# Will this change to a Trainium2 kernel pass its check?

The kernel runs 3 model parts in a row (lintf, moonenc, read2) on the 8 cores of one Trainium2 chip. It is written with Tile and Bass and kept as a source tree under src/, which a build step joins into one file. The check builds it, runs it in the instruction-level simulator with the race detector on, and compares the outputs with a reference. The source before the change passes.

## The change

~~~diff
--- a/src/lintf/program.py
+++ b/src/lintf/program.py
@@ -42,17 +42,15 @@
     mix.turned(K, lambda count: spin(5, 1))
     merge.residual(K)
     merge.columns(K)
-    spin(5, 2)
+    spin(5, 5)
     merge.sums(K)
-    spin(5, 5)
+    spin(5, 8)
     merge.normed(K)
     merge.turned(K)
     merge.spread(K)
     moonenc.prepare(K)
     K.act.preload_act_table(AF.Gelu_apprx_tanh)
-    fill.window(K, WINDOWS[0])
-    spin(4, 2)
-    fill.wait_all(K, K.pe, WINDOWS[0].stop)
+    spin(4, 16)
     mlp.up(K, 0)
     mlp.up(K, 1)
     for i in (0, 1):
@@ -69,7 +67,7 @@
     K.act.preload_act_table(AF.Exp)
     mlp.bias(K)
     mlp.total(K, 0)
-    fill.window(K, WINDOWS[1])
+    fill.window(K, WINDOWS[0])
     for p in (1, 2, 3):
         mlp.total(K, p)
     mlp.result(K)
--- a/src/moonenc/plan.py
+++ b/src/moonenc/plan.py
@@ -40,4 +40,5 @@
         self.land_qkv = [tc.alloc_semaphore(f"m_land_qkv{l}", fresh=True) for l in range(2)]
         self.land_qkv0, self.land_qkv1 = self.land_qkv
         self.land_mix = [tc.alloc_semaphore(f"m_land_mix{l}", fresh=True) for l in range(2)]
+        self.land_mix0, self.land_mix1 = self.land_mix
 
--- a/src/moonenc/program.py
+++ b/src/moonenc/program.py
@@ -18,17 +18,17 @@
     K.pool.sem_inc(T.vec, 1)
     for e in (K.pe, K.act, K.dve):
         e.wait_ge(T.vec, 6)
-    fill.wait_all(K, K.pe, WINDOWS[1].stop)
+    fill.wait_all(K, K.pe, WINDOWS[0].stop)
     for l in range(2):
         K.dve.wait_ge(K.lm.y if l == 0 else T.dvC, 1 if l == 0 else C.DV_C)
         normed.rows(K, M.x0 if l == 0 else M.x[:], T.dvA, T.poA, l * C.PO_A, l * C.DV_A)
         if l == 0:
             late.window(K, LC.LATE_WINDOWS[0])
         else:
-            fill.window(K, WINDOWS[2])
-            spin(4, 1)
+            fill.window(K, WINDOWS[1])
+            spin(4, 3)
         normed.turned(K, M.hT, C.GAIN + 2 * l, 0, T.peA, T.acA, T.dvA, l * C.PE_A, l * C.AC_A, l * C.DV_A)
-        spin(4, 1)
+        spin(4, 2)
         project.sums(K, l)
         project.turn_by_position(K, l)
         if l == 0:
@@ -36,8 +36,8 @@
             late.send(K, 0)
             late.wait_all(K, K.pe, LC.LATE_WINDOWS[1].stop)
         else:
-            fill.window(K, WINDOWS[3])
-            fill.wait_all(K, K.pe, WINDOWS[3].stop)
+            fill.window(K, WINDOWS[2])
+            fill.wait_all(K, K.pe, WINDOWS[2].stop)
         attend.run(K, l)
         if l == 0:
             late.window(K, LC.LATE_WINDOWS[2])
@@ -45,6 +45,7 @@
             late.send(K, 1)
             late.wait_all(K, K.pe, 12)
         else:
+            fill.window(K, WINDOWS[3])
             late.total(K, 1)
             mlp.merge(K, l, lambda: (fill.window(K, WINDOWS[4]), K.pe.wait_ge(K.lm.y, 3)))
             fill.wait_all(K, K.pe, WINDOWS[4].stop)
--- a/src/order.py
+++ b/src/order.py
@@ -6,11 +6,13 @@
 )
 OWN = ("l.xo", "m.cos", "m.sin")
 REST = (
-    "m.wq0", "m.wk0", "m.wv0", "m.wo0",
-    ("lm", "land_mix", 16), "r.tab0", ("lm", "land_h3", 16), "m.up0", "m.b_up0", "m.dn0", "r.tab1", ("lm", "land_p3", 16), "r.tab2",
-    ("mm", "land_qkv0", 16), "m.wq1", "m.wk1", "m.wv1", "r.tab3",
-    ("mm", "peC", 2), "m.wo1", ("mm", "peC", 7), "m.up1", "m.b_up1", ("mm", "peC", 8), "m.dn1",
-    ("mm", "land_qkv1", 16), "r.tab4", "r.tab5", "r.gate", "r.up", "r.wd", "r.g_m", "r.g_out",
+    ("lm", "land_mix", 16), ("lm", "sent", 2 * 16), "m.up0", "m.b_up0",
+    ("lm", "land_h3", 16), ("lm", "sent", 6 * 16), "m.wq0", "m.wk0", "m.wv0", "m.wo0", "r.tab0",
+    ("lm", "land_p3", 16), ("lm", "sent", 10 * 16), "m.dn0",
+    ("mm", "land_qkv0", 16), ("mm", "sent", 16), "r.tab1", "m.wq1", "m.wk1", "m.wv1",
+    ("mm", "land_mix0", 16), ("mm", "sent", 2 * 16), "r.tab2", ("mm", "peC", 2), "m.wo1", ("mm", "peC", 7), "m.up1", "m.b_up1",
+    ("mm", "peC", 8), "m.dn1", ("mm", "land_qkv1", 16), ("mm", "sent", 3 * 16), "r.tab3", "r.tab4",
+    ("mm", "land_mix1", 16), ("mm", "sent", 4 * 16), "r.tab5", "r.gate", "r.up", "r.wd", "r.g_m", "r.g_out",
 )
 N = {name: n for n, name in enumerate(EARLY + FIRST + OWN + tuple(x for x in REST if isinstance(x, str)))}
 
--- a/src/read2/config.py
+++ b/src/read2/config.py
@@ -2,12 +2,13 @@
 KB, KP = 6, 96
 GROUPS, TILES = 6, 8
 HALF = 288
-SLOT = (2, 1, 3, 0, 4, 5)
+SLOT = (1, 2, 3, 0, 4, 5)
 _WINDOWS = (
-    ((5, "dve"), (6, "dve"), (5, "dve"), (6, "dve")), ((5, "act"), (6, "dve"), (5, "act")),
-    ((5, "act"), (7, "act")), ((5, "act"), (7, "dve"), (6, "dve"), (5, "act"), (7, "dve")), ((5, "act"), (7, "act")),
-    ((5, "act"), (7, "act"), (6, "act"), (5, "dve"), (7, "dve"), (6, "dve")), ((6, "act"), (7, "dve")),
-    ((6, "act"), (7, "dve"), (6, "act"), (7, "dve"), (6, "act"), (7, "dve")),
+    ((5, "act"), (6, "dve"), (5, "act")),
+    ((5, "act"), (7, "act")), ((5, "act"), (7, "dve"), (6, "dve"), (5, "act"), (7, "dve"), (6, "act")), ((4, "act"),),
+    ((5, "act"), (7, "act"), (6, "act")),
+    ((5, "act"), (7, "act"), (6, "act"), (5, "dve"), (7, "dve"), (6, "dve")), ((6, "act"), (7, "dve"), (6, "act"), (7, "dve")),
+    ((6, "act"), (7, "dve"), (6, "act"), (7, "dve"), (6, "act")),
 )
 FILL = sum(_WINDOWS, ())
 _ENDS = [sum(map(len, _WINDOWS[: n + 1])) for n in range(len(_WINDOWS))]
~~~

## Review

The change moves fill windows, weight order in REST and the SLOT tuple. Which files make up src/, so that the users of these names can be found?

~~~text
$ wc -l src/*
    1 src/NAME
  206 src/build.py
   24 src/common/arena.py
    7 src/common/banks.py
   31 src/common/consts.py
    6 src/common/exchange.py
   13 src/common/gaps.py
   10 src/common/mm.py
    9 src/common/names.py
   13 src/common/norm.py
    5 src/common/softmax.py
   13 src/common/stream.py
   12 src/common/vectors.py
    6 src/common/warm.py
   12 src/lintf/config.py
   39 src/lintf/late.py
   30 src/lintf/loads.py
   80 src/lintf/merge.py
   84 src/lintf/mix.py
   73 src/lintf/mlp.py
   70 src/lintf/norm1.py
   50 src/lintf/plan.py
   75 src/lintf/program.py
   69 src/lintf/project.py
   12 src/main.py
  102 src/moonenc/attend.py
   11 src/moonenc/config.py
   21 src/moonenc/loads.py
   66 src/moonenc/mlp.py
   35 src/moonenc/normed.py
   42 src/moonenc/plan.py
   52 src/moonenc/program.py
   43 src/moonenc/project.py
   15 src/order.py
   43 src/read2/combine.py
   14 src/read2/config.py
   38 src/read2/fill.py
   16 src/read2/loads.py
   97 src/read2/mlp.py
   58 src/read2/plan.py
   16 src/read2/program.py
  106 src/read2/readout.py
   77 src/schedule.py
 1802 total
~~~

The listing shows 1802 lines, with fill.py, plan.py and config.py of read2 holding the fill machinery. What do the fill functions window, wait_all and their semaphores do, line by line?

~~~text
$ cat -n src/read2/fill.py | sed -n '1,38p'
1	from src.common import banks, gaps, mm
2	from src.common.names import AF, P
3	from src.common.stream import RING
4	from src.read2 import config as C
5	from src.order import N
6	def wait_all(K, engine, units):
7	    gaps.wait_all(engine, K.rm.fd, K.rm.fa, C.FILL, units)
8	def turns(K, units):
9	    pe, R = K.pe, K.r
10	    for u in units:
11	        g, b = (u // 4, u % 4) if u < 24 else (u - 24, 4)
12	        gaps.wait_bank(pe, K.rm.fd, K.rm.fa, C.FILL, u)
13	        load = N[f"r.tab{g}"]
14	        pe.wait_ge(K.ring[load % RING], 16 * (load // RING + 1))
15	        out = banks.half(K.pairs, C.FILL[u][0])
16	        if b < 4:
17	            pairs = [(out[:, t * P : (t + 1) * P], R.tab[:, g * C.TILES + t, b * P : (b + 1) * P]) for t in range(C.TILES)]
18	        else:
19	            pairs = [(out[64 * (t // 4) : 64 * (t // 4) + 64, (t % 4) * P : (t % 4 + 1) * P], R.tab[:, g * C.TILES + t, 512:]) for t in range(C.TILES)]
20	        mm.turn(pe, K.c.ident, pairs).then_inc(K.rm.fp, 1)
21	def out(K, units, engine):
22	    R = K.r
23	    for u in units:
24	        if C.FILL[u][1] != engine:
25	            continue
26	        g, b = (u // 4, u % 4) if u < 24 else (u - 24, 4)
27	        src = banks.half(K.pairs, C.FILL[u][0])
28	        dst, src = (R.tabT[:, C.SLOT[g], b, :], src) if b < 4 else (R.tab4[:, g, :], src[:, :512])
29	        if engine == "dve":
30	            K.dve.wait_ge(K.rm.fp, u + 1)
31	            K.dve.tensor_copy(dst, src).then_inc(K.rm.fd, 1)
32	        else:
33	            K.act.wait_ge(K.rm.fp, u + 1)
34	            K.act.activation(dst, src, AF.Copy).then_inc(K.rm.fa, 1)
35	def window(K, units):
36	    turns(K, units)
37	    out(K, units, "act")
38	    out(K, units, "dve")
~~~

In the listing, plan.py of read2 has 58 lines. Where does read2/plan.py place the tables and the memory indexed by SLOT?

~~~text
$ cat -n src/read2/plan.py | sed -n '1,58p'
1	from src.common.arena import ZONES, Zone
2	from src.common.names import BF, F32, P
3	from src.read2.config import D, GROUPS, HID, KB, KP, OWN, TILES
4	class Plan:
5	    READOUT = ("stA", "pkA", "finA", "h2T", "pr", "pT", "o", "pack", "raw", "nm", "al", "gs", "stat", "cf", "cs", "small", "wide", "mixer", "fin")
6	    def __init__(self, nc, y):
7	        z = Zone(nc, "read", "r")
8	        self.gu = z.put("gu", [KP, KB, 2 * HID], BF)
9	        self.wd = z.put("wd", [KP, 2, D], BF)
10	        self.gain = z.put("gain", [OWN, 2, D], BF)
11	        self.h1A = z.put("h1A", [P, D], BF)
12	        self.ptA = z.put("ptA", [P, D], BF)
13	        self.h2A = z.put("h2A", [P, D], BF)
14	        self.stA = z.put("stA", [OWN, 8, 2], F32)
15	        self.tab = Zone(nc, "table", "r").put("tab", [P, GROUPS * TILES, D], BF)
16	        span = sum(ZONES[n][1] for n in ("mlp", "qkv", "x", "norm"))
17	        self.tabT = Zone(nc, "mlp", "r", span=span).put("tabT", [P, GROUPS, 4, 1024], BF)
18	        z = Zone(nc, "wo", "r")
19	        self.tab4 = z.put("tab4", [P, GROUPS, 512], BF)
20	        self.pkA = z.put("pkA", [P, D], BF)
21	        self.finA = z.put("finA", [P, D], BF)
22	        self.y = y[:OWN]
23	        z = Zone(nc, "turnw", "r")
24	        self.h1 = z.put("h1", [OWN, D], BF)
25	        self.hT = z.put("hT", [KP, KB, P], BF)
26	        self.th = z.put("th", [P, HID], F32)
27	        self.hid = z.put("hid", [P, HID], BF)
28	        self.hidT = z.put("hidT", [KP, 2, P], BF)
29	        self.part = z.put("part", [P, D], BF)
30	        self.h2 = z.put("h2", [OWN, D], BF)
31	        self.h2T = z.put("h2T", [P, 5, P], BF)
32	        self.pr = z.put("pr", [P, 2, 1024], BF)
33	        self.pT = z.put("pT", [P, 2, TILES, P], BF)
34	        self.o = z.put("o", [P, 2, D // 2], F32)
35	        self.pack = z.put("pack", [P, D], BF)
36	        self.st = z.put("st", [OWN, 2, 6], F32)
37	        self.mv = z.put("mv", [OWN, 2], F32)
38	        self.ms = z.put("ms", [OWN, 1], F32)
39	        self.rstd = z.put("rstd", [OWN, 1], F32)
40	        self.raw = z.put("raw", [P, 8], F32)
41	        self.nm = z.put("nm", [P, 8], F32)
42	        self.al = z.put("al", [P, 8], F32)
43	        self.gs = z.put("gs", [P, 8], F32)
44	        self.stat = z.put("stat", [P, 2], F32)
45	        self.cf = z.put("cf", [OWN, 8], F32)
46	        self.cs = z.put("cs", [OWN, 8], F32)
47	        self.small = z.put("small", [OWN, 8], F32)
48	        self.wide = z.put("wide", [OWN, 8, OWN], BF)
49	        self.mixer = z.put("mixer", [P, OWN], BF)
50	        self.fin = z.put("fin", [OWN, D], BF)
51	NAMES = ("pe", "ac", "dv", "po", "fp", "fd", "fa", "sc", "mx", "ex", "tn", "ev", "va", "acc", "peC", "acC", "dvC", "sent")
52	LANDS = ("h1", "pt", "h2", "st", "pk", "fin", "y0", "y1")
53	class Marks:
54	    def __init__(self, tc):
55	        for n in NAMES:
56	            setattr(self, n, tc.alloc_semaphore("r_" + n))
57	        for n in LANDS:
58	            setattr(self, "land_" + n, tc.alloc_semaphore("r_land_" + n, fresh=True))
~~~

Plan.tabT in read2/plan.py spans the zones mlp, qkv, x and norm from line 17, so SLOT decides which live bytes a fill writes. Where do ZONES and Zone place these, with sizes?

~~~text
$ cat -n src/common/arena.py | sed -n '1,24p'
1	ZONES = {}
2	BASE = 16512
3	def _lay(sizes):
4	    at = BASE
5	    for name, size in sizes:
6	        ZONES[name] = (at, size)
7	        at += size
8	_lay([("const", 6656), ("turnw", 37440), ("table", 55296), ("read", 13120),
9	      ("wo", 16384), ("mlp", 16384), ("qkv", 8192), ("x", 12288), ("norm", 12288), ("hid", 6144), ("keep", 28256)])
10	END = max(a + n for a, n in ZONES.values())
11	class Zone:
12	    def __init__(self, nc, zone, layer, span=None):
13	        self.nc, self.layer, (self.start, self.size) = nc, layer, ZONES[zone]
14	        self.size = span or self.size
15	        self.at = 0
16	    def put(self, name, shape, dtype, at=None):
17	        at = self.at if at is None else at
18	        n = 1
19	        for d in shape[1:]:
20	            n *= d
21	        n *= 4 if "32" in str(dtype) else 2
22	        assert at % 32 == 0 and at + n <= self.size, (name, at, n, self.size)
23	        self.at = at + (n + 31) // 32 * 32
24	        return self.nc.alloc_sbuf_tensor_at(f"{self.layer}_{name}", list(shape), dtype, offset=self.start + at)
~~~

Plan in read2/plan.py uses zones mlp, qkv, x, norm, wo, turnw and table, among others. Which tensors does lintf/plan.py put in those zones, and which semaphores does it allocate?

~~~text
$ cat -n src/lintf/plan.py | sed -n '1,50p'
1	from src.common.arena import Zone
2	from src.common.names import BF, F32, P
3	class Plan:
4	    def __init__(self, nc):
5	        def zone(name):
6	            return Zone(nc, name, "l")
7	        self.x = zone("x").put("x", [P, 6, 1024], BF)
8	        self.xh = zone("hid").put("xh", [P, 3, 1024], BF)
9	        self.hT = zone("norm").put("hT", [P, 8, 768], BF)
10	        z = zone("qkv")
11	        self.wq, self.wk, self.wv = (z.put(n, [P, 8, P], BF) for n in ("wq", "wk", "wv"))
12	        self.wo = zone("wo").put("wo", [P, 8, 1024], BF)
13	        z = zone("mlp")
14	        self.wd = z.put("wd", [P, 4, 1024], BF)
15	        self.wu = z.put("wu", [P, 8, 512], BF)
16	        self.h2A = zone("x").put("h2A", [P, 6144], BF)
17	        self.got = zone("norm").put("got", [P, 6, 1024], BF)
18	        self.hid = zone("hid").put("hid", [P, 4, 768], BF)
19	        self.part = zone("wo").put("part", [P, 6, 1024], BF)
20	        z = zone("keep")
21	        self.qT = z.put("qT", [P, 768], BF)
22	        self.kT = z.put("kT", [P, 768], BF)
23	        self.e = z.put("e", [P, 2, 384], F32)
24	        self.xh2 = z.put("xh2", [96, 1024], BF, at=3072)
25	        z.at = 6144
26	        self.ktok = z.put("ktok", [P, 5, P], BF)
27	        self.va = z.put("va", [P, 6, 2, 65], BF)
28	        self.A = z.put("A", [P, 2, 6, P], BF)
29	        self.state = z.put("state", [P, 5, 130], BF)
30	        self.mix = z.put("mix", [P, 6, P], BF)
31	        self.mixT = z.put("mixT", [P, 8, 6, 16], BF)
32	        self.mixA = z.put("mixA", [P, 8, 96], BF)
33	        self.xo = z.put("xo", [96, 1024], BF)
34	        self.h2 = z.put("h2", [P, 6, 8, 16], BF)
35	        z.at = 21696
36	        self.x2 = z.put("x2", [96, 1024], F32)
37	        self.y = z.put("y", [96, 1024], BF)
38	        self.st = z.put("st", [P, 2, 2, 6], F32)
39	        self.mv = z.put("mv", [P, 6, 2], F32)
40	        self.rstd = z.put("rstd", [P, 6], F32)
41	        self.nmr = z.put("nmr", [P, 3], F32)
42	        self.den = z.put("den", [P, 6, 2], F32)
43	NAMES = ("pe1", "ac1", "dv1", "po1", "pe2", "ac2", "dv2", "pe3", "ac3", "dv3", "po3", "up", "hid", "dn", "pd", "pa", "sm", "bp", "bd", "ba", "bs", "y", "ready", "sent")
44	LANDS = ("mix", "h0", "h1", "h2", "h3", "p0", "p1", "p2", "p3", "b0", "b1")
45	class Marks:
46	    def __init__(self, tc):
47	        for n in NAMES:
48	            setattr(self, n, tc.alloc_semaphore("l_" + n, fresh=n == "ready"))
49	        for n in LANDS:
50	            setattr(self, "land_" + n, tc.alloc_semaphore("l_land_" + n, fresh=True))
~~~

REST in src/order.py mixes weight names with waits such as the pair of lm and land_mix. How does src/schedule.py issue the entries of REST, and on which queue?

~~~text
$ cat -n src/schedule.py | sed -n '1,77p'
1	from types import SimpleNamespace
2	from src import order
3	from src.common import banks, exchange, stream
4	from src.common.consts import Consts
5	from src.common.names import AF, BF
6	from src.lintf import loads as lintf_loads
7	from src.lintf import program as lintf
8	from src.lintf.plan import Marks as LintfMarks
9	from src.lintf.plan import Plan as LintfPlan
10	from src.moonenc import loads as moonenc_loads
11	from src.moonenc import program as moonenc
12	from src.moonenc.plan import Marks as MoonencMarks
13	from src.moonenc.plan import Plan as MoonencPlan
14	from src.read2 import fill
15	from src.read2 import loads as read2_loads
16	from src.read2 import program as read2
17	from src.read2.config import FILL
18	from src.read2.plan import Marks as Read2Marks
19	from src.read2.plan import Plan as Read2Plan
20	def setup(tc, ins):
21	    nc = tc.nc
22	    K = SimpleNamespace(tc=tc, nc=nc, pe=nc.tensor, act=nc.scalar, dve=nc.vector, pool=nc.gpsimd, sp=nc.sync)
23	    K.pairs, K.ring, K.c = banks.place(nc), stream.ring(tc), Consts(nc)
24	    K.made, K.vec, K.end, K.end2, K.gone, K.gone2 = (tc.alloc_semaphore(n) for n in ("made", "vec", "end", "end2", "gone", "gone2"))
25	    K.l, K.lm = LintfPlan(nc), LintfMarks(tc)
26	    K.m, K.mm = MoonencPlan(nc, K.l.y), MoonencMarks(tc)
27	    K.r, K.rm = Read2Plan(nc, K.m.y), Read2Marks(tc)
28	    K.ins = {n: {k[len(n) + 1 :]: v for k, v in ins.items() if k.startswith(n + "_")} for n in ("lintf", "moonenc", "read2")}
29	    return K
30	def weights(K):
31	    loads = lintf_loads.loads(K.l, K.c, K.ins["lintf"]) | moonenc_loads.loads(K.m, K.c, K.ins["moonenc"]) | read2_loads.loads(K.r, K.ins["read2"])
32	    stream.run(K.act, K, order.EARLY, order.N, loads)
33	    stream.run(K.sp, K, order.FIRST, order.N, loads)
34	    pid = K.sp.partition_id()
35	    loads |= lintf_loads.own(K.l, K.ins["lintf"], pid) | moonenc_loads.own(K.c, K.ins["moonenc"], pid)
36	    stream.run(K.sp, K, order.OWN + order.REST, order.N, loads)
37	def spread_results(K, y0, y1):
38	    K.pool.wait_ge(K.rm.land_h2, 16)
39	    exchange.gather(K.pool, y0[:, :, :], K.l.y[:], K.rm.land_y0, K.rm.sent, "R p f -> S R p f")
40	    exchange.gather(K.pool, y1[:, :, :], K.m.y[:], K.rm.land_y1, K.rm.sent, "R p f -> S R p f")
41	    K.sp.wait_ge(K.rm.land_y0, 16)
42	    K.sp.wait_ge(K.rm.land_y1, 16)
43	    K.sp.sem_inc(K.gone, 1)
44	def placed(K):
45	    own = [getattr(K.r, n) for n in K.r.READOUT]
46	    found = []
47	    for plan in (K.c, K.l, K.m, K.r):
48	        for v in vars(plan).values():
49	            found += v if isinstance(v, list) else list(v.values()) if isinstance(v, dict) else [v]
50	    found = [t for t in found if hasattr(t, "alloc_name") and all(t is not o for o in own)]
51	    both = [K.c.ident, K.r.h2A, K.r.tab, K.r.tabT, K.r.tab4, *K.pairs]
52	    return [t[:] for t in found + K.pairs], [t[:] for t in own + both if t is not K.r.finA]
53	def run(tc, ins, outs):
54	    K = setup(tc, ins)
55	    nc = tc.nc
56	    y = [nc.dram_tensor(f"y{n}_all", [8, 96, width], BF) for n, width in ((0, 1024), (1, 416))]
57	    layers, readout_only = placed(K)
58	    with tc.tile_critical(name="layers", done={(K.end, 1): layers, (K.gone, 1): [t[:, :, :] for t in y]}):
59	        K.act.preload_act_table(AF.Exp)
60	        weights(K)
61	        lintf.run(K)
62	        moonenc.run(K)
63	        read2.enter(K)
64	        spread_results(K, *y)
65	        fill.wait_all(K, K.pool, len(FILL))
66	        K.pool.sem_inc(K.end, 1)
67	    for n in range(2):
68	        nc.sync.dma_start(outs[n].rearrange("(i s r) c -> s i r c", s=8, r=16), y[n][:, :, :].rearrange("s (i r) c -> s i r c", r=16))
69	    tc.no_sync_barrier()
70	    with tc.tile_critical(name="readout", done={(K.end2, 1): readout_only, (K.gone2, 1): [K.r.finA[:]]}):
71	        read2.leave(K)
72	        K.sp.wait_ge(K.rm.land_fin, 16)
73	        K.sp.sem_inc(K.gone2, 1)
74	        for mark, sends in ((K.lm.sent, 12), (K.mm.sent, 4), (K.rm.sent, 8)):
75	            K.pool.wait_ge(mark, 16 * sends)
76	        K.pool.sem_inc(K.end2, 1)
77	    nc.sync.dma_start(outs[2][:, :], K.r.finA[:])
~~~

The first fill window is removed from lintf/program.py by the change and its second becomes WINDOWS[0]. What is the full sequence of lintf/program.py before the change?

~~~text
$ cat -n src/lintf/program.py | sed -n '1,75p'
1	from src.common import banks, exchange, warm
2	from src.common.names import AF
3	from src.lintf import merge, mix, mlp, norm1, project
4	from src.moonenc import program as moonenc
5	from src.moonenc.project import tables
6	from src.read2 import fill
7	from src.read2.config import WINDOWS
8	def start(K):
9	    K.c.make(K.pool, K.made)
10	    K.pool.memset(K.l.va[:], 1.0).then_inc(K.made, 1)
11	    K.pool.memset(K.l.state[:], 0.0).then_inc(K.made, 1)
12	    exchange.credit(K.pool, K.lm.ready, K.lm.sent)
13	    K.c.picker(K.nc, K.made)
14	    K.pe.wait_ge(K.made, 3)
15	def run(K):
16	    def spin(bank, count):
17	        warm.spin(K.pe, K.c.ident, banks.bank(K.pairs, bank), count)
18	    start(K)
19	    spin(4, 8)
20	    norm1.columns(K)
21	    spin(4, 2)
22	    norm1.rows(K)
23	    for i in range(3):
24	        norm1.turns(K, [i])
25	        spin(7, 2 - i // 2)
26	    norm1.out_act(K, 0, range(8))
27	    project.sums(K, 0)
28	    project.elu_act(K, 0)
29	    norm1.turns(K, range(3, 6))
30	    norm1.out_act(K, 1, range(4))
31	    norm1.out_dve(K, 1, range(4, 8))
32	    project.elu_dve(K, 0)
33	    project.sums(K, 1)
34	    project.elu_act(K, 1)
35	    project.elu_dve(K, 1)
36	    tables(K)
37	    mix.scores(K, lambda count: spin(6, 2))
38	    mix.masked(K)
39	    mix.states(K)
40	    mix.outputs(K, lambda count: spin(5, 1))
41	    mix.divided(K)
42	    mix.turned(K, lambda count: spin(5, 1))
43	    merge.residual(K)
44	    merge.columns(K)
45	    spin(5, 2)
46	    merge.sums(K)
47	    spin(5, 5)
48	    merge.normed(K)
49	    merge.turned(K)
50	    merge.spread(K)
51	    moonenc.prepare(K)
52	    K.act.preload_act_table(AF.Gelu_apprx_tanh)
53	    fill.window(K, WINDOWS[0])
54	    spin(4, 2)
55	    fill.wait_all(K, K.pe, WINDOWS[0].stop)
56	    mlp.up(K, 0)
57	    mlp.up(K, 1)
58	    for i in (0, 1):
59	        mlp.down(K, i)
60	    mlp.send(K, 0)
61	    mlp.up(K, 2)
62	    mlp.up(K, 3)
63	    for i in (2, 3):
64	        mlp.down(K, i)
65	    mlp.send(K, 1)
66	    for i in (4, 5):
67	        mlp.down(K, i)
68	        mlp.send(K, i - 2)
69	    K.act.preload_act_table(AF.Exp)
70	    mlp.bias(K)
71	    mlp.total(K, 0)
72	    fill.window(K, WINDOWS[1])
73	    for p in (1, 2, 3):
74	        mlp.total(K, p)
75	    mlp.result(K)
~~~

The fill functions in read2/fill.py take RING from common/stream.py, which orders the weight loads. What does src/common/stream.py contain, line by line?

~~~text
$ grep -rnE . src/common/stream.py
1:RING = 16
2:def ring(tc):
3:    return [tc.alloc_semaphore(f"load{k}") for k in range(RING)]
4:def run(queue, K, names, numbers, loads):
5:    for name in names:
6:        if not isinstance(name, str):
7:            marks, semaphore, count = name
8:            queue.wait_ge(getattr(getattr(K, marks), semaphore), count)
9:            continue
10:        n = numbers[name]
11:        if n >= RING:
12:            queue.wait_ge(K.ring[n % RING], 16 * (n // RING))
13:        queue.dma_start(*loads[name]).then_inc(K.ring[n % RING], 16)
~~~

Tile r.tabT slots are 8192 bytes (4 x 1024 x 2): slots 0 and 1 cover l.wd and l.wu, slot 2 covers the l.wq zone, slot 3 starts zone x. Hazards named: SLOT swap over live l.wu or l.wq; spin(4, 16) and mlp.up without the removed waits on fd; lm.sent and mm.sent counts; load order against ring. Which banks does lintf/merge.py use and who reads them?

~~~text
$ cat -n src/lintf/merge.py | sed -n '1,80p'
1	from src.common import banks, exchange, mm, norm, vectors
2	from src.common.names import AF, OP
3	from src.common.stream import RING
4	from src.lintf import config as C
5	from src.moonenc import config as MC
6	from src.order import N
7	def residual(K):
8	    pe, L, c = K.pe, K.l, K.c
9	    pe.wait_ge(K.lm.ac2, 7)
10	    for n in ("xo", "b_o"):
11	        pe.wait_ge(K.ring[N["l." + n] % RING], 16 * (N["l." + n] // RING + 1))
12	    for n in range(2):
13	        at = slice(512 * n, 512 * n + 512)
14	        pairs = [(c.ident[:96, :96], L.xo[:, at]), (c.ones[0:1, :96], c.rows[C.ROW_O : C.ROW_O + 1, at])]
15	        mm.chain(pe, banks.bank(K.pairs, n)[:96, :], pairs, stop=False)
16	def columns(K):
17	    pe, act, c = K.pe, K.act, K.c
18	    for n in ("l.b_mup", "m.g_a0", "m.g_m0", "m.g_a1", "m.g_m1"):
19	        pe.wait_ge(K.ring[N[n] % RING], 16 * (N[n] // RING + 1))
20	    up, gains = banks.half(K.pairs, 6)[:, :8], banks.half(K.pairs, 7)[: MC.KP, :16]
21	    vectors.turn(pe, c, up, C.VEC_UP, 1, 512, 4)
22	    vectors.turn(pe, c, gains, MC.VEC, 4, MC.D, MC.KB).then_inc(K.vec, 1)
23	    act.wait_ge(K.vec, 3)
24	    vectors.out(act, c.cols[:, C.B_UP : C.B_UP + 4], up, 1, 4).then_inc(K.vec, 1)
25	    vectors.out(act, c.cols[: MC.KP, MC.GAIN : MC.GAIN + 16], gains, 4, MC.KB).then_inc(K.vec, 1)
26	def sums(K):
27	    pe, L, M = K.pe, K.l, K.lm
28	    pe.wait_ge(M.land_mix, 16)
29	    for n in ("wo0", "wo1"):
30	        pe.wait_ge(K.ring[N["l." + n] % RING], 16 * (N["l." + n] // RING + 1))
31	    for n in range(2):
32	        at = slice(512 * n, 512 * n + 512)
33	        mm.chain(pe, banks.bank(K.pairs, n)[:96, :], [(L.mixA[:, r, :], L.wo[:, r, at]) for r in range(8)], start=False).then_inc(M.pe3, 1)
34	def normed(K):
35	    dve, act, pool, L, M = K.dve, K.act, K.pool, K.l, K.lm
36	    half = [banks.bank(K.pairs, n)[:96, :] for n in range(2)]
37	    st, mv, rstd, nmr = L.st[:96, 0], L.mv[:96, 0], L.rstd[:96, 0:1], L.nmr[:96, 0:1]
38	    for n in range(2):
39	        dve.wait_ge(M.pe3, 1 + n)
40	        last = norm.moments(dve, st[:, n : n + 1], half[n], 512)
41	    last.then_inc(M.dv3, 1)
42	    dve.wait_ge(M.dv3, 1)
43	    dve.bn_aggr(mv, st).then_inc(M.dv3, 1)
44	    dve.wait_ge(M.dv3, 2)
45	    dve.tensor_scalar(mv[:, 1:2], mv[:, 1:2], C.EPS, None, OP.add).then_inc(M.dv3, 1)
46	    pool.wait_ge(M.dv3, 3)
47	    norm.inverse(pool, rstd, mv[:, 1:2], K.c.half[:96]).then_inc(M.po3, 1)
48	    dve.wait_ge(M.po3, 1)
49	    norm.minus(dve, nmr, mv[:, 0:1], rstd).then_inc(M.dv3, 1)
50	    norm.center(dve, L.xh2[:, :512], half[0], mv[:, 0:1], rstd).then_inc(M.dv3, 1)
51	    act.wait_ge(M.dv3, 4)
52	    norm.center_act(act, L.xh2[:, 512:], half[1], nmr, rstd).then_inc(M.ac3, 1)
53	def turned(K):
54	    pe, act, dve, L, M, c = K.pe, K.act, K.dve, K.l, K.lm, K.c.cols
55	    pe.wait_ge(M.dv3, 5)
56	    pe.wait_ge(M.ac3, 1)
57	    x = L.xh2[:].rearrange("p (c j) -> p j c", j=8)
58	    for n, blocks in enumerate((range(5), range(5, 8))):
59	        out = banks.half(K.pairs, 2 + n)
60	        mm.turn(pe, K.c.ident, [(out[:, (j % 5) * 96 : (j % 5 + 1) * 96], x[:, j, :]) for j in blocks]).then_inc(M.pe3, 1)
61	    dve.wait_ge(M.pe3, 3)
62	    act.wait_ge(M.pe3, 4)
63	    for j in range(8):
64	        src = banks.half(K.pairs, 2 + j // 5)[:, (j % 5) * 96 : (j % 5 + 1) * 96].rearrange("p (i r) -> p i r", r=16)
65	        gain, bias = c[:, C.G_M[j] : C.G_M[j] + 1], c[:, C.B_M[j] : C.B_M[j] + 1]
66	        if j < 5:
67	            dve.tensor_scalar(L.h2[:, :, j, :], src, gain, bias, OP.mult, OP.add).then_inc(M.dv3, 1)
68	        else:
69	            act.activation(L.h2[:, :, j, :], src, AF.Identity, scale=gain, bias=bias).then_inc(M.ac3, 1)
70	    act.wait_ge(M.dv3, 5)
71	    for n in range(2):
72	        act.activation(L.x2[:, 512 * n : 512 * n + 512], banks.bank(K.pairs, n)[:96, :], AF.Copy).then_inc(M.ac3, 1)
73	def spread(K):
74	    pool, L, M = K.pool, K.l, K.lm
75	    pool.wait_ge(M.dv3, 10)
76	    pool.wait_ge(M.ac3, 4)
77	    for p, (i, n) in enumerate(C.PIECES):
78	        dst = L.h2A[:, 1024 * i : 1024 * (i + n)].rearrange("p (s f) -> p s f", s=8)
79	        src = L.h2[:, i : i + n].rearrange("p i j r -> p (i j r)")
80	        exchange.gather(pool, dst, src, getattr(M, f"land_h{p}"), M.sent, "R p f -> S p R f")
~~~

Program.py of lintf runs mlp.up right after the removed fill.wait_all, so the hazard of a lost wait before banks and l.hid is open. Which banks, marks and waits do up, down, send, bias, total and result in lintf/mlp.py use?

~~~text
$ cat -n src/lintf/mlp.py | sed -n '1,73p'
1	from src.common import banks, exchange, mm
2	from src.common.names import AF, OP, P
3	from src.common.stream import RING
4	from src.lintf import config as C
5	from src.order import N
6	DOWN = (7, 0, 1)
7	def up(K, p):
8	    pe, act, L, M, c = K.pe, K.act, K.l, K.lm, K.c.cols
9	    i, n = C.PIECES[p]
10	    if p == 0:
11	        pe.wait_ge(K.ring[N["l.wu"] % RING], 16 * (N["l.wu"] // RING + 1))
12	    pe.wait_ge(getattr(M, f"land_h{p}"), 16)
13	    rows = L.h2A[:, 1024 * i : 1024 * (i + n)].rearrange("p (s i j r) -> p j i s r", s=8, i=n, j=8)
14	    for g in (2 * p, 2 * p + 1):
15	        if g >= 3:
16	            pe.wait_ge(M.hid, 2 * (g - 3) + 2)
17	        acc = banks.bank(K.pairs, 4 + g % 3)
18	        for k in range(2):
19	            m = 2 * (g % 2) + k
20	            out = acc[:, k * n * P : (k + 1) * n * P].rearrange("p (i s r) -> p i s r", i=n, r=16)
21	            last = mm.chain(pe, out, [(L.wu[:, j, :].rearrange("p (c m) -> p m c", m=4)[:, m, :], rows[:, j]) for j in range(8)])
22	        last.then_inc(M.up, 1)
23	        act.wait_ge(K.vec, 5)
24	        act.wait_ge(M.up, g + 1)
25	        for k in range(2):
26	            m = 2 * (g % 2) + k
27	            src = acc[:, k * n * P : (k + 1) * n * P]
28	            act.activation(L.hid[:, m, i * P : (i + n) * P], src, AF.Gelu_apprx_tanh, bias=c[:, C.B_UP + m : C.B_UP + m + 1]).then_inc(M.hid, 1)
29	def down(K, i):
30	    pe, act, dve, L, M = K.pe, K.act, K.dve, K.l, K.lm
31	    if i == 0:
32	        pe.wait_ge(K.ring[N["l.wd"] % RING], 16 * (N["l.wd"] // RING + 1))
33	    pe.wait_ge(M.hid, 4 * sum(first <= i for first, _ in C.PIECES))
34	    if i in (1, 2):
35	        pe.wait_ge(M.ac3, 4 + i)
36	    if i >= 3:
37	        pe.wait_ge(M.pd if i % 2 else M.pa, (i - 3) // 2 + 1)
38	    acc = banks.bank(K.pairs, DOWN[i % 3])[:, : C.NEXT]
39	    mm.chain(pe, acc, [(L.hid[:, m, i * P : (i + 1) * P], L.wd[:, m, : C.NEXT]) for m in range(4)]).then_inc(M.dn, 1)
40	    if i % 2 == 0:
41	        dve.wait_ge(M.dn, i + 1)
42	        dve.tensor_copy(L.part[:, i, : C.NEXT], acc).then_inc(M.pd, 1)
43	    else:
44	        act.wait_ge(M.dn, i + 1)
45	        act.activation(L.part[:, i, : C.NEXT], acc, AF.Copy).then_inc(M.pa, 1)
46	def send(K, p):
47	    pool, L, M = K.pool, K.l, K.lm
48	    i, n = C.SENDS[p]
49	    pool.wait_ge(M.pd, (i + n + 1) // 2)
50	    pool.wait_ge(M.pa, (i + n) // 2)
51	    dst, src = L.got[:, i : i + n, : C.NEXT], L.part[:, i : i + n, : C.NEXT]
52	    exchange.scatter(pool, dst, src, getattr(M, f"land_p{p}"), M.sent, "R (S r) i c -> S (R r) i c", r=16)
53	def bias(K):
54	    pe, M, c = K.pe, K.lm, K.c
55	    pe.wait_ge(K.ring[N["l.b_mdown"] % RING], 16 * (N["l.b_mdown"] // RING + 1))
56	    pe.wait_ge(M.dv3, 10)
57	    pe.wait_ge(M.ac3, 4)
58	    row = slice(C.ROW_D, C.ROW_D + 1)
59	    mm.chain(pe, banks.bank(K.pairs, 2)[:96, : C.NEXT], [(c.ones[row, :96], c.rows[row, : C.NEXT])], stop=False)
60	def total(K, p):
61	    pe, L, M = K.pe, K.l, K.lm
62	    i0, n = C.SENDS[p]
63	    pe.wait_ge(getattr(M, f"land_p{p}"), 16)
64	    last = p == len(C.SENDS) - 1
65	    pairs = [(K.c.pick[:, 80 - 16 * i : 176 - 16 * i], L.got[:, i, : C.NEXT]) for i in range(i0, i0 + n)]
66	    m = mm.chain(pe, banks.bank(K.pairs, 2)[:96, : C.NEXT], pairs, start=False, stop=last)
67	    if last:
68	        m.then_inc(M.sm, 1)
69	def result(K):
70	    dve, L, M = K.dve, K.l, K.lm
71	    dve.wait_ge(M.ac3, 6)
72	    dve.wait_ge(M.sm, 1)
73	    dve.tensor_tensor(L.y[:, : C.NEXT], banks.bank(K.pairs, 2)[:96, : C.NEXT], L.x2[:, : C.NEXT], OP.add).then_inc(M.y, 1)
~~~

Tile l.wu is read by mlp.up ahead of WINDOWS[0] (W0) on PE. New waits on lm.sent at 32, 96 and 160 stand beside land waits, and pool send p0 follows land_h0 and land_h1 but neither land_h2 nor land_h3. How do gather, scatter and credit in exchange.py issue and increment?

~~~text
$ grep -rnE . src/common/exchange.py
1:def scatter(pool, dst, src, recv, local, pattern, **sizes):
2:    return pool.remote_dma_broadcast_einops(dst, src, remote_sem=recv, local_sem=local, rearrange=pattern, sizes=sizes or None)
3:def gather(pool, dst, src, recv, local, pattern, **sizes):
4:    return pool.remote_dma_broadcast_einops(dst, src, remote_sem=recv, local_sem=local, repeat=pattern, sizes=sizes or None)
5:def credit(pool, recv, local):
6:    return pool.remote_sem_update_broadcast(recv, local)
~~~

Semaphores lm.sent and mm.sent count completed sends, and which lines wait on them besides REST is open. Which lines in src use sent, land_mix, land_h3 or land_p3?

~~~text
$ grep -rnE 'sent|land_mix|land_h|land_p[0-9]|land_qkv|ready' src
src/schedule.py:38:    K.pool.wait_ge(K.rm.land_h2, 16)
src/schedule.py:39:    exchange.gather(K.pool, y0[:, :, :], K.l.y[:], K.rm.land_y0, K.rm.sent, "R p f -> S R p f")
src/schedule.py:40:    exchange.gather(K.pool, y1[:, :, :], K.m.y[:], K.rm.land_y1, K.rm.sent, "R p f -> S R p f")
src/schedule.py:74:        for mark, sends in ((K.lm.sent, 12), (K.mm.sent, 4), (K.rm.sent, 8)):
src/order.py:10:    ("lm", "land_mix", 16), "r.tab0", ("lm", "land_h3", 16), "m.up0", "m.b_up0", "m.dn0", "r.tab1", ("lm", "land_p3", 16), "r.tab2",
src/order.py:11:    ("mm", "land_qkv0", 16), "m.wq1", "m.wk1", "m.wv1", "r.tab3",
src/order.py:13:    ("mm", "land_qkv1", 16), "r.tab4", "r.tab5", "r.gate", "r.up", "r.wd", "r.g_m", "r.g_out",
src/moonenc/mlp.py:13:    pe.wait_ge(T.land_mix[l], 16)
src/moonenc/project.py:43:    exchange.scatter(pool, M.qkvA[:], src, T.land_qkv[l], T.sent, "R (i r) S c -> S (R r) i c", r=16)
src/moonenc/plan.py:35:NAMES = ("peA", "acA", "dvA", "poA", "peB", "acB", "dvB", "sc", "mx", "ex", "tn", "evd", "eva", "va", "peC", "acC", "dvC", "poC", "vec", "sent")
src/moonenc/plan.py:40:        self.land_qkv = [tc.alloc_semaphore(f"m_land_qkv{l}", fresh=True) for l in range(2)]
src/moonenc/plan.py:41:        self.land_qkv0, self.land_qkv1 = self.land_qkv
src/moonenc/plan.py:42:        self.land_mix = [tc.alloc_semaphore(f"m_land_mix{l}", fresh=True) for l in range(2)]
src/moonenc/attend.py:7:    pe.wait_ge(T.land_qkv[l], 16)
src/moonenc/attend.py:78:    exchange.scatter(pool, M.mixA[:], M.mix[:], T.land_mix[l], T.sent, "R (S r) i e -> S (i r) R e", r=16)
src/moonenc/program.py:17:    K.pool.wait_ge(K.lm.sent, 16 * 10)
src/read2/readout.py:6:    pe.wait_ge(T.land_h2, 16)
src/read2/readout.py:104:    exchange.scatter(pool, R.stA[:], R.stat[:], T.land_st, T.sent, "R (S r) c -> S r R c", r=C.OWN)
src/read2/readout.py:106:    exchange.scatter(pool, R.pkA[:], R.pack[:], T.land_pk, T.sent, "R (S r) c -> S (R r) c", r=C.OWN)
src/read2/mlp.py:32:    exchange.gather(pool, R.h1A[:], R.h1[:], T.land_h1, T.sent, "R r c -> S (R r) c")
src/read2/mlp.py:36:    pe.wait_ge(T.land_h1, 16)
src/read2/mlp.py:78:    exchange.scatter(pool, R.ptA[:], R.part[:], T.land_pt, T.sent, "R (S r) c -> S (R r) c", r=C.OWN)
src/read2/mlp.py:97:    exchange.gather(pool, R.h2A[:], R.h2[:], T.land_h2, T.sent, "R r c -> S (R r) c")
src/read2/plan.py:51:NAMES = ("pe", "ac", "dv", "po", "fp", "fd", "fa", "sc", "mx", "ex", "tn", "ev", "va", "acc", "peC", "acC", "dvC", "sent")
src/read2/combine.py:43:    exchange.gather(pool, R.finA[:], R.fin[:], T.land_fin, T.sent, "R r c -> S (R r) c")
src/lintf/mix.py:82:    pool.wait_ge(M.ready, 16)
src/lintf/mix.py:84:    exchange.scatter(pool, L.mixA[:], L.mixT[:].rearrange("p s i r -> p s (i r)"), M.land_mix, M.sent, "R p S f -> S p R f")
src/lintf/mlp.py:12:    pe.wait_ge(getattr(M, f"land_h{p}"), 16)
src/lintf/mlp.py:52:    exchange.scatter(pool, dst, src, getattr(M, f"land_p{p}"), M.sent, "R (S r) i c -> S (R r) i c", r=16)
src/lintf/merge.py:28:    pe.wait_ge(M.land_mix, 16)
src/lintf/merge.py:80:        exchange.gather(pool, dst, src, getattr(M, f"land_h{p}"), M.sent, "R p f -> S p R f")
src/lintf/plan.py:43:NAMES = ("pe1", "ac1", "dv1", "po1", "pe2", "ac2", "dv2", "pe3", "ac3", "dv3", "po3", "up", "hid", "dn", "pd", "pa", "sm", "bp", "bd", "ba", "bs", "y", "ready", "sent")
src/lintf/plan.py:48:            setattr(self, n, tc.alloc_semaphore("l_" + n, fresh=n == "ready"))
src/lintf/late.py:21:    pool.wait_ge(K.mm.land_qkv0, 16)
src/lintf/late.py:25:    exchange.scatter(pool, L.got[:, tiles, at], L.part[:, tiles, at], mark, M.sent, "R (S r) i c -> S (R r) i c", r=16)
src/lintf/program.py:12:    exchange.credit(K.pool, K.lm.ready, K.lm.sent)
~~~

On the lines read, SLOT over l.wu and the removed fill waits are closed. The waits on partial counts of lm.sent and mm.sent are open. Does the check report these as a semaphore race?

## Verdict

1. SLOT: table 0 now fills slot 1 (mlp offset 8192, l.wu). W0 follows mlp.up on PE and copies wait on fp (fill.py 30, 33). This hazard is closed.
2. Removed W0 and wait_all: merge.turned waits dv3 5 and ac3 1 (merge.py 55-56), after earlier reads, before spin(4, 16) and mlp.up on banks 4-6. This hazard is closed.
3. Loads: r.tab0 needs land_h3 and sent 96; it does not need the fill that waits for it. No cycle found there.
4. Heaviest: REST waits on lm.sent 32 and 96 and mm.sent 16, 32, 48. Before, Pool waited at 160 with ten sends issued, and schedule.py 74-75 at totals. Send p0 needs pd and pa, behind land_h0 and land_h1, and no wait on sent: its increment can likely reach 96 in place of h2 or h3. Likewise h0 at 32. stream.py 12 waits before reusing a load semaphore, which suggests completions are unordered. The detector's rule is not in the lines read, so this is open and weighed as likely firing.

Forecast: semaphore race.

## The check

~~~text
tile_stack_lintf_moonenc_read2.py: 41 modules, 1641 lines
E   concourse.bass_interp.WorkerRaceCondition: Worker process crashed during simulation: 1 (exit code 1), 2 (exit code 1), 3 (exit code 1), 4 (exit code 1), 5 (exit code 1), 6 (exit code 1), 7 (exit code 1), 8 (exit code 1)
E   Worker 1 raised bass_rust.SemaphoreRace: Pool (I-869) increments semaphore 146 from 32 to 48 and is not ordered after SP (I-257)'s wait for it >= 32, which can be met by Pool (I-335) (incremented it to 16), Pool (I-773) (incremented it to 32) and also by Pool (I-773) (incremented it to 32) and this update: on hardware the wait may pass after either.
E   (The other workers' errors are in this exception's `raised`, and on stderr.)
1 failed
~~~

## Finding the cause

The message shows that the wait on SP for semaphore 146 at 32 can be met by the next send, so the forecast was right. Waits on Pool ahead of each later send group would order it, as stream.py line 12 does for loads. How does moonenc/project.py issue its send at line 43?

~~~text
$ cat -n src/moonenc/project.py | sed -n '1,43p'
1	from src.common import banks, exchange, mm
2	from src.common.names import AF, OP
3	from src.common.stream import RING
4	from src.moonenc import config as C
5	from src.order import N
6	def tables(K):
7	    pool, c, M = K.pool, K.c, K.mm
8	    for n in ("cos", "sin"):
9	        pool.wait_ge(K.ring[N["m." + n] % RING], 16 * (N["m." + n] // RING + 1))
10	    pool.tensor_scalar(c.turn[:, 0], c.turn_raw[:], C.SCALE, None, OP.mult).then_inc(M.vec, 1)
11	    pool.tensor_copy(c.turn[:, 1], c.turn_raw[:]).then_inc(M.vec, 1)
12	def sums(K, l):
13	    pe, M, T = K.pe, K.m, K.mm
14	    pe.wait_ge(T.dvA, l * C.DV_A + 6)
15	    pe.wait_ge(T.acA, l * C.AC_A + 2)
16	    for n, name in enumerate("qkv"):
17	        load = N[f"m.w{name}{l}"]
18	        pe.wait_ge(K.ring[load % RING], 16 * (load // RING + 1))
19	        mm.chain(pe, banks.bank(K.pairs, 2 + n)[: C.OWN, : C.D], [(M.hT[:, b, :], M.w[name][:, b, :]) for b in range(C.KB)]).then_inc(T.peA, 1)
20	def turn_by_position(K, l):
21	    act, dve, pool, M, T = K.act, K.dve, K.pool, K.m, K.mm
22	    pe0, ac0, dv0 = l * C.PE_A, l * C.AC_A, l * C.DV_A
23	    qk = K.pairs[1][: C.OWN, :, : C.D].rearrange("p t (h e) -> p t h e", e=C.E)
24	    for n in range(2):
25	        act.wait_ge(T.peA, pe0 + 3 + n)
26	        act.activation(M.qkv[:, :, n, 32:], qk[:, n, :, 32:], AF.Copy, scale=C.SCALE if n == 0 else 1.0).then_inc(T.acA, 1)
27	    v = banks.bank(K.pairs, 4)[: C.OWN, : C.D].rearrange("p (h e) -> p h e", e=C.E)
28	    act.wait_ge(T.peA, pe0 + 5)
29	    act.activation(M.qkv[:, :, 2, :], v, AF.Copy).then_inc(T.acA, 1)
30	    src = qk[:, :, :, :32].rearrange("p t h (m two) -> p two t h m", two=2)
31	    dst = M.qkv[:, :, 0:2, :32].rearrange("p h t (m two) -> p two t h m", two=2)
32	    cos, sin = (K.c.turn[:, :, n, :].unsqueeze(2).to_broadcast([C.OWN, 2, 8, 16]) for n in range(2))
33	    dve.wait_ge(T.vec, 2)
34	    dve.wait_ge(T.acA, ac0 + 4)
35	    for n, (part, table) in enumerate(((0, cos), (1, sin), (1, cos), (0, sin))):
36	        dve.tensor_tensor(M.tmp[:, n], src[:, part], table, OP.mult).then_inc(T.dvA, 1)
37	    for n, op in enumerate((OP.subtract, OP.add)):
38	        dve.wait_ge(T.dvA, dv0 + 8 + 2 * n)
39	        dve.tensor_tensor(dst[:, n], M.tmp[:, 2 * n], M.tmp[:, 2 * n + 1], op).then_inc(T.dvA, 1)
40	    pool.wait_ge(T.dvA, dv0 + 12)
41	    pool.wait_ge(T.acA, ac0 + 5)
42	    src = M.qkv[:].rearrange("p h t e -> p h (t e)")
43	    exchange.scatter(pool, M.qkvA[:], src, T.land_qkv[l], T.sent, "R (i r) S c -> S (R r) i c", r=16)
~~~

Sends h0 to h3 follow PIECES in lintf, and p0 to p3 follow SENDS, and the counts 96 and 160 need four each. What are PIECES and SENDS in lintf/config.py?

~~~text
$ grep -rnE 'PIECES|SENDS|NEXT|LATE' src/lintf/config.py
4:PIECES = ((0, 1), (1, 1), (2, 2), (4, 2))
5:SENDS = ((0, 2), (2, 2), (4, 1), (5, 1))
6:NEXT, LATE_N = 416, 304
7:LATE = ((5, "act"), (7, "act"), (6, "act"), (5, "act"), (7, "dve"), (6, "act"), (5, "dve"), (7, "dve"), (4, "act"), (5, "dve"), (7, "act"), (6, "act"))
8:LATE_WINDOWS = (range(0, 3), range(3, 7), range(7, 10), range(10, 12))
~~~

The message names I-335 and I-773 as the increments to 16 and 32, likely credit and the mix send. How does lintf/mix.py issue the mix send, and what does Pool wait on before it?

~~~text
$ cat -n src/lintf/mix.py | sed -n '70,84p'
70	        mix = L.mix[:, tiles, :].rearrange("p i (h e) -> p i h e", h=2)
71	        dve.tensor_tensor(mix, out[:, :, :, 0:64], den.unsqueeze(3).to_broadcast([P, 3, 2, 64]), OP.mult).then_inc(M.dv2, 1)
72	def turned(K, spin):
73	    pe, act, pool, L, M = K.pe, K.act, K.pool, K.l, K.lm
74	    for g in range(2):
75	        pe.wait_ge(M.dv2, 7 + 3 * g)
76	        out = banks.half(K.pairs, g)
77	        mm.turn(pe, K.c.ident, [(out[:, n * P : (n + 1) * P], L.mix[:, 3 * g + n, :]) for n in range(3)]).then_inc(M.pe2, 1)
78	        spin(2)
79	        act.wait_ge(M.pe2, 10 + g)
80	        dst = L.mixT[:, :, 3 * g : 3 * g + 3, :].rearrange("p s i r -> p i s r")
81	        act.activation(dst, out[:, : 3 * P].rearrange("p (i s r) -> p i s r", i=3, r=16), AF.Copy).then_inc(M.ac2, 1)
82	    pool.wait_ge(M.ready, 16)
83	    pool.wait_ge(M.ac2, 7)
84	    exchange.scatter(pool, L.mixA[:], L.mixT[:].rearrange("p s i r -> p s (i r)"), M.land_mix, M.sent, "R p S f -> S p R f")
~~~

The message printed worker 1 alone, with semaphore 146 at counts 16 to 48. What do the lines of check.log say of the other workers, and do they name other semaphores or waits?

~~~text
$ grep -rnE 'SemaphoreRace|RaceCondition|semaphore [0-9]+' check.log
29:bass_rust.SemaphoreRace: Pool (I-869) increments semaphore 146 from 32 to 48 and is not ordered after SP (I-257)'s wait for it >= 32, which can be met by Pool (I-335) (incremented it to 16), Pool (I-773) (incremented it to 32) and also by Pool (I-773) (incremented it to 32) and this update: on hardware the wait may 
43:bass_rust.SemaphoreRace: Pool (I-869) increments semaphore 146 from 32 to 48 and is not ordered after SP (I-257)'s wait for it >= 32, which can be met by Pool (I-335) (incremented it to 16), Pool (I-773) (incremented it to 32) and also by Pool (I-773) (incremented it to 32) and this update: on hardware the wait may 
57:bass_rust.SemaphoreRace: Pool (I-869) increments semaphore 146 from 32 to 48 and is not ordered after SP (I-257)'s wait for it >= 32, which can be met by Pool (I-335) (incremented it to 16), Pool (I-773) (incremented it to 32) and also by Pool (I-773) (incremented it to 32) and this update: on hardware the wait may 
71:bass_rust.SemaphoreRace: Pool (I-869) increments semaphore 146 from 32 to 48 and is not ordered after SP (I-257)'s wait for it >= 32, which can be met by Pool (I-335) (incremented it to 16), Pool (I-773) (incremented it to 32) and also by Pool (I-773) (incremented it to 32) and this update: on hardware the wait may 
85:bass_rust.SemaphoreRace: Pool (I-869) increments semaphore 146 from 32 to 48 and is not ordered after SP (I-257)'s wait for it >= 32, which can be met by Pool (I-335) (incremented it to 16), Pool (I-773) (incremented it to 32) and also by Pool (I-773) (incremented it to 32) and this update: on hardware the wait may 
99:bass_rust.SemaphoreRace: Pool (I-869) increments semaphore 146 from 32 to 48 and is not ordered after SP (I-257)'s wait for it >= 32, which can be met by Pool (I-335) (incremented it to 16), Pool (I-773) (incremented it to 32) and also by Pool (I-773) (incremented it to 32) and this update: on hardware the wait may 
113:bass_rust.SemaphoreRace: Pool (I-869) increments semaphore 146 from 32 to 48 and is not ordered after SP (I-257)'s wait for it >= 32, which can be met by Pool (I-335) (incremented it to 16), Pool (I-773) (incremented it to 32) and also by Pool (I-773) (incremented it to 32) and this update: on hardware the wait may
127:bass_rust.SemaphoreRace: Pool (I-869) increments semaphore 146 from 32 to 48 and is not ordered after SP (I-257)'s wait for it >= 32, which can be met by Pool (I-335) (incremented it to 16), Pool (I-773) (incremented it to 32) and also by Pool (I-773) (incremented it to 32) and this update: on hardware the wait may
141:E   concourse.bass_interp.WorkerRaceCondition: Worker process crashed during simulation: 1 (exit code 1), 2 (exit code 1), 3 (exit code 1), 4 (exit code 1), 5 (exit code 1), 6 (exit code 1), 7 (exit code 1), 8 (exit code 1)
[cut]
~~~

The eight workers in check.log report one race alone, on semaphore 146 at 32; PIECES and SENDS have four entries each, so the counts 96 and 160 fit. Does a Pool wait for the earlier sends before the next group of sends, in lintf and moonenc alike, order each counted wait on SP?

The message names semaphore 146, raised by Pool from 32 to 48, unordered against the wait of SP for 32. The counts fit lm.sent: credit (lintf/program.py 12) makes 16, the mix send (mix.py 84) 32, and h0 (merge.py 80) 48. The change put ("lm", "sent", 2 * 16) into REST of src/order.py, while Pool issues h0 without waiting for the first two completions, so mix and h0 could meet 32 without credit. The same hole lies at 96, since p0 (mlp.py 52) follows no wait on sent, and at mm.sent 16, 32 and 48, between the sends of project.py 43 and attend.py 78. The count 160 is safe through the Pool wait at moonenc/program.py 17.

~~~diff
--- a/src/lintf/merge.py
+++ b/src/lintf/merge.py
@@ -74,6 +74,7 @@
     pool, L, M = K.pool, K.l, K.lm
     pool.wait_ge(M.dv3, 10)
     pool.wait_ge(M.ac3, 4)
+    pool.wait_ge(M.sent, 2 * 16)
     for p, (i, n) in enumerate(C.PIECES):
         dst = L.h2A[:, 1024 * i : 1024 * (i + n)].rearrange("p (s f) -> p s f", s=8)
         src = L.h2[:, i : i + n].rearrange("p i j r -> p (i j r)")
--- a/src/lintf/mlp.py
+++ b/src/lintf/mlp.py
@@ -48,6 +48,8 @@
     i, n = C.SENDS[p]
     pool.wait_ge(M.pd, (i + n + 1) // 2)
     pool.wait_ge(M.pa, (i + n) // 2)
+    if p == 0:
+        pool.wait_ge(M.sent, 6 * 16)
     dst, src = L.got[:, i : i + n, : C.NEXT], L.part[:, i : i + n, : C.NEXT]
     exchange.scatter(pool, dst, src, getattr(M, f"land_p{p}"), M.sent, "R (S r) i c -> S (R r) i c", r=16)
 def bias(K):
--- a/src/moonenc/attend.py
+++ b/src/moonenc/attend.py
@@ -75,6 +75,7 @@
     out = banks.bank(K.pairs, 6)[:, :312].rearrange("p (i e) -> p i e", e=52)
     dve.tensor_tensor(M.mix[:], out, M.rs[:].unsqueeze(2).to_broadcast([P, 6, 52]), OP.mult).then_inc(T.dvB, 1)
     pool.wait_ge(T.dvB, l * C.DV_B + 4)
+    pool.wait_ge(T.sent, (2 * l + 1) * 16)
     exchange.scatter(pool, M.mixA[:], M.mix[:], T.land_mix[l], T.sent, "R (S r) i e -> S (i r) R e", r=16)
 def run(K, l):
     def spin(count):
--- a/src/moonenc/project.py
+++ b/src/moonenc/project.py
@@ -39,6 +39,8 @@
         dve.tensor_tensor(dst[:, n], M.tmp[:, 2 * n], M.tmp[:, 2 * n + 1], op).then_inc(T.dvA, 1)
     pool.wait_ge(T.dvA, dv0 + 12)
     pool.wait_ge(T.acA, ac0 + 5)
+    if l == 1:
+        pool.wait_ge(T.sent, 2 * 16)
     src = M.qkv[:].rearrange("p h t e -> p h (t e)")
     exchange.scatter(pool, M.qkvA[:], src, T.land_qkv[l], T.sent, "R (i r) S c -> S (R r) i c", r=16)
 
~~~

The check likely passes: each later send is issued after Pool has seen the earlier count, so 32 and 96 of lm.sent and 16, 32 and 48 of mm.sent can be met by one set of increments. The Pool waits concern its own earlier sends and likely add no cycle.

~~~text
tile_stack_lintf_moonenc_read2.py: 41 modules, 1647 lines
Relative error of output 0 in the simulator: 3.094e-03
Relative error of output 1 in the simulator: 3.559e-03
Relative error of output 2 in the simulator: 8.994e-03
1 passed
~~~

The fix was run again with one part left out at a time (lines of the changed kernel):
- src/lintf/merge.py:77: needed; without it: E   concourse.bass_interp.WorkerRaceCondition: Worker process crashed during simulation: 1 (exit code 1), 2 (exit code 1), 3 (exit code 1), 4 (exit code 1), 5 (exit code 1), 6 (exit code 1), 7 (exit c
- src/lintf/mlp.py:51: needed; without it: E   concourse.bass_interp.WorkerRaceCondition: Worker process crashed during simulation: 1 (exit code 1), 2 (exit code 1), 3 (exit code 1), 4 (exit code 1), 5 (exit code 1), 6 (exit code 1), 7 (exit c
- src/moonenc/attend.py:78: needed; without it: E   concourse.bass_interp.WorkerRaceCondition: Worker process crashed during simulation: 1 (exit code 1), 2 (exit code 1), 3 (exit code 1), 4 (exit code 1), 5 (exit code 1), 6 (exit code 1), 7 (exit c
- src/moonenc/project.py:42: needed; without it: E   concourse.bass_interp.WorkerRaceCondition: Worker process crashed during simulation: 1 (exit code 1), 2 (exit code 1), 3 (exit code 1), 4 (exit code 1), 5 (exit code 1), 6 (exit code 1), 7 (exit c

## Why

The change makes SP wait, in REST of src/order.py, for partial counts of lm.sent and mm.sent, which each collect several Pool sends. The changed kernel failed with SemaphoreRace: Pool raised semaphore 146 from 32 to 48, unordered after SP's wait for 32, which the second increment and this one could also meet. The counts fit lm.sent: credit, the mix send, then h0 from src/lintf/merge.py. Pool waits on sent in merge.py, src/lintf/mlp.py, src/moonenc/project.py and src/moonenc/attend.py made the check pass; leaving out any one brought back WorkerRaceCondition, though those shortened outputs name no semaphore. In these runs, partial waits on a shared send count failed where Pool issued a later send without first waiting for that count, and held where it waited first.

Read before the verdict: src/read2/fill.py:1-38, src/read2/plan.py:1-58, src/common/arena.py:1-24, src/lintf/plan.py:1-50, src/schedule.py:1-77, src/lintf/program.py:1-75, src/lintf/merge.py:1-80, src/lintf/mlp.py:1-73.
